# Will this change to a Trainium2 kernel pass its check?

The kernel runs 3 model parts in a row (olmo, olmoed, whisper) on the 8 cores of one Trainium2 chip. It is written with Tile and Bass and kept as a source tree under src/, which a build step joins into one file. The check builds it, runs it in the instruction-level simulator with the race detector on, and compares the outputs with a reference. The source before the change passes.

## The change

~~~diff
--- a/src/olmo/plan.py
+++ b/src/olmo/plan.py
@@ -3,15 +3,13 @@
 from src.common.types import P
 def plan(k, cfg, small):
     nc, ins, add = k.nc, k.ins, k.stream.add
-    def prompt(tb):
-        nc.sync.dma_start(out=small["x"][tb][:], in_=ins["olmo_x"][tb * P : (tb + 1) * P, :])
+    for tb in range(2):
+        nc.scalar.dma_start(out=small["x"][tb][:], in_=ins["olmo_x"][tb * P : (tb + 1) * P, :])
     load_tables(k, cfg, small["gain"], small["turn"], nc.scalar)
     nc.scalar.dma_start(out=small["g_a2"][:], in_=ins["olmo_g_a2"][:].rearrange("(p b) -> p b", b=2))
     nc.scalar.dma_start(out=small["g_m2"][:], in_=ins["olmo_g_m2"][:].rearrange("(j c) -> j c", j=8))
-    k.stream.small(lambda: prompt(0))
     add("olmo_q", shard(ins["olmo_w_q"][:, :]))
     add("olmo_k", shard(ins["olmo_w_k"][:, :]))
-    k.stream.small(lambda: prompt(1))
     add("olmo_v", shard(ins["olmo_w_v"][:, :]))
     add("olmo_o", by_head(ins["olmo_w_o"][:, :]))
     for i in range(2):
--- a/src/schedule.py
+++ b/src/schedule.py
@@ -36,7 +36,7 @@
     return out
 def olmo(k, small):
     c0, c1 = Chain(OLMO, 0), Chain(OLMO, 1)
-    k.stream.run(3)
+    k.stream.run(7)
     k.sp_pid()
     w = {n: cut(k.stream.get(f"olmo_{n}"), 16, 256) for n in "qkv"}
     with k.stage("olmo", "qkv"):
@@ -59,7 +59,6 @@
         v = [values(k, c0, h0, w["v"])]
     with k.stage("olmo", "attend"):
         attend(k, c0, qT, kT, v, rows)
-        k.stream.run(3, after=k.marks["qk_stats0"])
         w["o"] = cut(k.stream.get("olmo_o"), 16, 256)
     with k.stage("olmo", "attend1"):
         q1T, k1T = flip_both(k, c1, tq, tk)
@@ -68,7 +67,6 @@
         k.stream.forget("olmo_q", "olmo_k", "olmo_v")
     with k.stage("olmo", "proj"):
         join.send_output(k, c0, project_out(k, c0, w["o"]), small["g_a2"])
-        k.stream.run(2, after=k.marks["mixes0"])
     with k.stage("olmo", "proj1"):
         join.send_output(k, c1, project_out(k, c1, w["o"]), small["g_a2"])
         k.stream.forget("olmo_o")
@@ -76,7 +74,7 @@
         gain = k.sb("g_m2_rows", [P, 256], BF)
         spread_rows(k, gain[:], small["g_m2"][:])
         m0 = mlp.Mlp(k, c0, join.join(k, c0, xT[0]))
-        k.stream.run(12, after=k.marks["ys0"])
+        k.stream.run(13, after=k.marks["ys0"])
     with k.stage("olmo", "mlp"):
         gated.run(m0.block(0))
         m1 = mlp.Mlp(k, c1, join.join(k, c1, xT[1]))
@@ -86,9 +84,9 @@
         gated.run(m0.down())
         k.filler.add("mlp1", m1.rest(m1.block(1), m1.down()))
     with k.stage("olmo", "finish"):
-        k.fill(4000)
+        k.fill(5000)
         return finish.finish(k, c0, own[0], gain), own[1], gain
-def olmoed(k, small, x2, second):
+def olmoed(k, small, x2, memory, vec, second):
     c = Chain(OLMOED, 0)
     with k.stage("olmoed", "enter"):
         gain = k.sb("g_a_rows", [P, 256], BF)
@@ -96,7 +94,7 @@
         e_enter.send_input(k, OLMOED, x2, gain)
         tables = make_tables(k, OLMOED, small["gain"], small["turn"])
         k.exchange.gather("y0_rows0", x2[:], ROWS, j=8, i=16)
-        k.fill(6000)
+        k.fill(8000)
         hT = e_enter.receive_input(k)
         h = lambda kt: hT[:, kt]
     w = {n: cut(k.stream.get(f"olmoed_{n}"), 16, 256) for n in "qkvo"}
@@ -107,15 +105,16 @@
         qkv.send_stat(k, c, stat)
         v = values(k, c, h, w["v"])
         qT, kT = flip_both(k, c, tq, tk)
-        k.fill(1500)
+        k.fill(7000)
     with k.stage("olmoed", "attend"):
         attend(k, c, [qT], [kT], [v], rows)
         k.stream.done("olmoed_q", "olmoed_k", "olmoed_v")
-        k.fill(5000)
+        k.filler.add("memory", memory.steps(k, WHISPER, vec))
+        k.fill(8000)
     with k.stage("olmoed", "proj"):
         e_join.send_residual(k, c, project_out(k, c, w["o"]))
         k.stream.done("olmoed_o")
-        k.fill(5000)
+        k.fill(9000)
     with k.stage("olmoed", "join"):
         x1T, h2T = e_join.join(k, c, small["g_m"])
         k.filler.finish("mlp1")
@@ -188,7 +187,6 @@
             k.dve_pid()
             k.make_consts()
             x2, own, gain = olmo(k, small["olmo"])
-            k.filler.add("memory", memory.steps(k, WHISPER, vec))
-            x3 = olmoed(k, small["olmoed"], x2, lambda: second_block(k, own, gain))
+            x3 = olmoed(k, small["olmoed"], x2, memory, vec, lambda: second_block(k, own, gain))
             whisper(k, x3, memory, vec)
 
~~~

## Review

The change moves prompt loads to nc.scalar, runs seven stream transfers up front, removes two later runs, changes fill amounts and starts the memory filler inside olmoed. Which files make up src?

~~~text
$ wc -l src/*
    1 src/NAME
  206 src/build.py
   49 src/common/arena.py
   37 src/common/attention.py
   24 src/common/banks.py
   25 src/common/boxes.py
    4 src/common/chain.py
   31 src/common/consts.py
   19 src/common/exchange.py
   18 src/common/filler.py
   34 src/common/gated.py
   40 src/common/kernel.py
   20 src/common/norms.py
    4 src/common/order.py
   29 src/common/owners.py
    5 src/common/pe.py
   50 src/common/plan.py
   15 src/common/proj.py
   29 src/common/qkv.py
   27 src/common/rope.py
   18 src/common/slots.py
   45 src/common/stream.py
   10 src/common/types.py
    6 src/main.py
   53 src/olmo/buffers.py
    4 src/olmo/config.py
   12 src/olmo/enter.py
   14 src/olmo/finish.py
   24 src/olmo/join.py
   31 src/olmo/mlp.py
   22 src/olmo/plan.py
   36 src/olmoed/buffers.py
    5 src/olmoed/config.py
   21 src/olmoed/enter.py
   30 src/olmoed/experts.py
    7 src/olmoed/finish.py
   23 src/olmoed/join.py
   23 src/olmoed/plan.py
  193 src/schedule.py
   23 src/shards.py
    7 src/stages.py
   50 src/whisper/buffers.py
   12 src/whisper/config.py
   48 src/whisper/crossattn.py
   30 src/whisper/enter.py
   25 src/whisper/heads.py
   46 src/whisper/memory.py
   33 src/whisper/mlp.py
   33 src/whisper/plan.py
   28 src/whisper/residual.py
   35 src/whisper/selfattn.py
   35 src/whisper/vectors.py
 1649 total
~~~

The change edits src/schedule.py in several stages: the runs of 3, 3, 2 and 12 through the OLMo stages become 7 and 13. What order do the later stages of src/schedule.py hold?

~~~text
$ cat -n src/schedule.py | sed -n '80,159p'
80	    with k.stage("olmo", "mlp"):
81	        gated.run(m0.block(0))
82	        m1 = mlp.Mlp(k, c1, join.join(k, c1, xT[1]))
83	        own = [own_rows(k, f"x1_own{m.ch.tb}", m.x1T) for m in (m0, m1)]
84	        gated.run(m1.block(0))
85	        gated.run(m0.block(1))
86	        gated.run(m0.down())
87	        k.filler.add("mlp1", m1.rest(m1.block(1), m1.down()))
88	    with k.stage("olmo", "finish"):
89	        k.fill(4000)
90	        return finish.finish(k, c0, own[0], gain), own[1], gain
91	def olmoed(k, small, x2, second):
92	    c = Chain(OLMOED, 0)
93	    with k.stage("olmoed", "enter"):
94	        gain = k.sb("g_a_rows", [P, 256], BF)
95	        spread_rows(k, gain[:], small["g_a"][:])
96	        e_enter.send_input(k, OLMOED, x2, gain)
97	        tables = make_tables(k, OLMOED, small["gain"], small["turn"])
98	        k.exchange.gather("y0_rows0", x2[:], ROWS, j=8, i=16)
99	        k.fill(6000)
100	        hT = e_enter.receive_input(k)
101	        h = lambda kt: hT[:, kt]
102	    w = {n: cut(k.stream.get(f"olmoed_{n}"), 16, 256) for n in "qkvo"}
103	    with k.stage("olmoed", "qkv"):
104	        stat, rows = k.sb("qk_stat", [P, 2]), k.sb("k_rows", [P, P])
105	        tq = qkv.turned(k, c, 0, qkv.project(k, h, w["q"]), stat, tables)
106	        tk = qkv.turned(k, c, 1, qkv.project(k, h, w["k"]), stat, tables)
107	        qkv.send_stat(k, c, stat)
108	        v = values(k, c, h, w["v"])
109	        qT, kT = flip_both(k, c, tq, tk)
110	        k.fill(1500)
111	    with k.stage("olmoed", "attend"):
112	        attend(k, c, [qT], [kT], [v], rows)
113	        k.stream.done("olmoed_q", "olmoed_k", "olmoed_v")
114	        k.fill(5000)
115	    with k.stage("olmoed", "proj"):
116	        e_join.send_residual(k, c, project_out(k, c, w["o"]))
117	        k.stream.done("olmoed_o")
118	        k.fill(5000)
119	    with k.stage("olmoed", "join"):
120	        x1T, h2T = e_join.join(k, c, small["g_m"])
121	        k.filler.finish("mlp1")
122	    with k.stage("olmoed", "experts"):
123	        experts.experts(k, OLMOED, h2T, small["gates_bf"])
124	        x1_own = own_rows(k, "x1_own", x1T)
125	    with k.stage("olmoed", "finish"):
126	        second()
127	        k.fill(2000)
128	        return e_finish.finish(k, x1_own)
129	def second_block(k, own, gain):
130	    with k.stage("olmo", "finish1"):
131	        x2 = finish.finish(k, Chain(OLMO, 1), own, gain)
132	        k.exchange.gather("y0_rows1", x2[:], ROWS, j=8, i=16)
133	def whisper(k, x3, memory, vec):
134	    nc, outs = k.nc, k.outs
135	    with k.stage("whisper", "enter"):
136	        w_enter.send_input(k, WHISPER, x3, vec)
137	        k.exchange.gather("y1_rows", x3[:], ROWS, j=8, i=16)
138	        k.fill(5000)
139	        hT = w_enter.receive_input(k)
140	        x = k.sb("wh_x", [96, 160], BF)
141	        y1 = k.exchange.receive("y1_rows")
142	        nc.sync.dma_start(out=x[:], in_=y1[0:96, bass.ds(k.sp_pid() * 160, 160)])
143	        nc.sync.dma_start(out=outs[1][:, :], in_=y1)
144	        for tb in range(2):
145	            nc.sync.dma_start(out=outs[0][tb * P : (tb + 1) * P, :], in_=k.exchange.receive(f"y0_rows{tb}"))
146	    qk, vo, cqo = (k.stream.get(f"wh_{n}") for n in ("qk", "vo", "cqo"))
147	    with k.stage("whisper", "selfattn"):
148	        self_attention(k, WHISPER, hT, whisper_plan.head_cols(qk, 0), whisper_plan.head_cols(qk, 1), whisper_plan.head_cols(vo, 0), vec)
149	        k.fill(4000)
150	    with k.stage("whisper", "selfout"):
151	        y = heads.project_out(k, "wh_mixes1", whisper_plan.out_cols(vo), vec.row("b_o"))
152	        x1 = residual.send_residual(k, 1, y, x)
153	        k.fill(4000)
154	        hT = residual.receive_norm(k, WHISPER, 1, vec.norm("g_c"), vec.norm("b_c"))
155	        k.filler.finish("memory")
156	    with k.stage("whisper", "cross"):
157	        cross_attention(k, WHISPER, hT, whisper_plan.head_cols(cqo, 0), memory, vec)
158	    with k.stage("whisper", "crossout"):
159	        y = heads.project_out(k, "wh_mixes2", whisper_plan.out_cols(cqo), vec.row("b_co"))
~~~

The file list shows src/common/stream.py with 45 lines, which likely counts the stream runs that the change alters. What does one unit of run mean, and how do small, add, done and forget act?

~~~text
$ cat -n src/common/stream.py | sed -n '1,45p'
1	from src.common.order import wait_for
2	from src.common.types import BF, P
3	SLOTS = 16
4	SLOT = 4096
5	RUN = 1024
6	class Stream:
7	    def __init__(self, k, stack):
8	        self.k = k
9	        self.pool = stack.enter_context(k.tc.sbuf_pool(name="ring", bufs=SLOTS))
10	        self.landed = [k.tc.alloc_semaphore(f"landed{i}") for i in range(SLOTS)]
11	        self.items, self.slots, self.next, self.turn, self.gate = [], {}, 0, 0, None
12	    def add(self, name, parts):
13	        self.items.append((name, parts))
14	    def small(self, load):
15	        self.items.append((None, load))
16	    def run(self, slots, after=None):
17	        self.gate = after or self.gate
18	        while self.next < len(self.items) and (slots or self.items[self.next][0] is None):
19	            name, what = self.items[self.next]
20	            self.next += 1
21	            if name is None:
22	                what()
23	            else:
24	                self._load(name, what)
25	                slots -= 1
26	    def _load(self, name, parts):
27	        parts = parts() if callable(parts) else parts
28	        slot, sem = self.pool.tile([P, SLOT], BF, tag="slot", name=f"w_{name}"), self.landed[self.turn % SLOTS]
29	        self.turn += 1
30	        with self.k.tc.tile_critical(name=f"load_{name}", done={(sem, 16 * len(parts)): [slot]}) as section:
31	            for view, src in parts:
32	                self.k.nc.sync.dma_start(out=view(slot), in_=src, max_dma_last_dim=RUN).then_inc(sem, 16)
33	        if self.gate is not None:
34	            wait_for(self.k.tc, section, self.gate, "keeps the DMA engines free for an exchange")
35	            self.gate = None
36	        self.slots[name] = slot
37	    def get(self, name):
38	        return self.slots[name]
39	    def forget(self, *names):
40	        for name in names:
41	            del self.slots[name]
42	    def done(self, *names):
43	        for name in names:
44	            del self.slots[name]
45	            self.run(1)
~~~

The change edits src/olmo/plan.py, which queues the prompts and weights. What is the whole order of stream additions in that file?

~~~text
$ cat -n src/olmo/plan.py | sed -n '1,22p'
1	from src.common.rope import load_tables
2	from src.common.slots import by_head, columns, shard, tall
3	from src.common.types import P
4	def plan(k, cfg, small):
5	    nc, ins, add = k.nc, k.ins, k.stream.add
6	    def prompt(tb):
7	        nc.sync.dma_start(out=small["x"][tb][:], in_=ins["olmo_x"][tb * P : (tb + 1) * P, :])
8	    load_tables(k, cfg, small["gain"], small["turn"], nc.scalar)
9	    nc.scalar.dma_start(out=small["g_a2"][:], in_=ins["olmo_g_a2"][:].rearrange("(p b) -> p b", b=2))
10	    nc.scalar.dma_start(out=small["g_m2"][:], in_=ins["olmo_g_m2"][:].rearrange("(j c) -> j c", j=8))
11	    k.stream.small(lambda: prompt(0))
12	    add("olmo_q", shard(ins["olmo_w_q"][:, :]))
13	    add("olmo_k", shard(ins["olmo_w_k"][:, :]))
14	    k.stream.small(lambda: prompt(1))
15	    add("olmo_v", shard(ins["olmo_w_v"][:, :]))
16	    add("olmo_o", by_head(ins["olmo_w_o"][:, :]))
17	    for i in range(2):
18	        for w in ("gate", "up"):
19	            for h in range(2):
20	                add(f"olmo_{w}{i}{h}", columns(ins[f"olmo_w_{w}"][:, 512 * i : 512 * i + 512], 4 * h, 4))
21	    for i in range(4):
22	        add(f"olmo_down{i}", tall(ins["olmo_w_down"][:, :], 2 * i, 2))
~~~

The file list shows src/common/arena.py with 49 lines, whose name suggests memory placement. How do tiles get offsets?

~~~text
$ cat -n src/common/arena.py | sed -n '1,49p'
1	from src.common.types import BF
2	from src.stages import STAGES
3	GRAIN = 32
4	def up(n):
5	    return (n + GRAIN - 1) // GRAIN * GRAIN
6	class Buffer:
7	    def __init__(self, layer, tag, size, first, last, copies):
8	        self.key, self.size, self.copies = (layer, tag), up(size), copies
9	        self.first, self.last, self.at = STAGES.index(first), STAGES.index(last), None
10	        assert self.first <= self.last, self.key
11	    def meets(self, other):
12	        return self.first <= other.last and other.first <= self.last
13	def read_plan(layer, text):
14	    for line in text.strip().split("\n"):
15	        tag, size, first, last, *more = line.split()
16	        first, last = (s if "." in s else f"{layer}.{s}" for s in (first, last))
17	        yield Buffer(layer, tag, int(size), first, last, int(more[0]) if more else 1)
18	def place(buffers):
19	    placed = []
20	    for b in sorted(buffers, key=lambda b: (-b.size * b.copies, b.first)):
21	        b.at = 0
22	        for other in sorted((o for o in placed if b.meets(o)), key=lambda o: o.at):
23	            if b.at + b.size * b.copies <= other.at:
24	                break
25	            b.at = max(b.at, other.at + other.size * other.copies)
26	        placed.append(b)
27	    return max(b.at + b.size * b.copies for b in placed)
28	class Arena:
29	    def __init__(self, tc, stack, plans):
30	        buffers = [b for layer, text in plans.items() for b in read_plan(layer, text)]
31	        self.size = place(buffers)
32	        self.plan = {b.key: b for b in buffers}
33	        assert len(self.plan) == len(buffers), "a tag is planned twice"
34	        self.pool = stack.enter_context(tc.sbuf_pool(name="arena", bufs=1))
35	        self.count = 0
36	    def tile(self, layer, tag, shape, dtype):
37	        b = self.plan.get((layer, tag)) or self.plan[("all", tag)]
38	        size = 2 if dtype == BF else 4
39	        for n in shape[1:]:
40	            size *= n
41	        assert size <= b.size, f"{b.key}: {size} > {b.size}"
42	        self.count += 1
43	        pad = [128, b.size // (2 if dtype == BF else 4)]
44	        whole = self.pool.tile(pad, dtype, tag=f"{b.key[0]}_{tag}", offset=b.at, bufs=b.copies, name=f"{b.key[0]}_{tag}_{self.count}")
45	        flat = whole[0 : shape[0], 0 : size // (2 if dtype == BF else 4)]
46	        if len(shape) == 2:
47	            return flat
48	        names = "abcdef"[: len(shape) - 1]
49	        return flat.rearrange(f"p ({' '.join(names)}) -> p {' '.join(names)}", **{n: s for n, s in zip(names[:-1], shape[1:-1])})
~~~

The change passes memory and vec into olmoed, and the file list shows src/whisper/memory.py. Which tiles, banks and streams do the memory steps use?

~~~text
$ cat -n src/whisper/memory.py | sed -n '1,46p'
1	from src.common.slots import cut
2	from src.common.types import ALU, BF, P
3	from src.whisper.heads import PLACES
4	from src.whisper.plan import head_cols
5	class Memory:
6	    def __init__(self, k, cfg):
7	        self.keys, self.values = k.sb("wh_keys", [65, 3, cfg.frames], BF), k.sb("wh_values", [P, 12, 3, 65], BF)
8	    def steps(self, k, cfg, vec):
9	        nc = k.nc
10	        nc.gpsimd.memset(self.values[:, :, :, 64:65], 1.0)
11	        nc.gpsimd.memset(self.keys[64:65], 1.0)
12	        for ch in range(4):
13	            mem = cut(k.stream.get(f"wh_mem{ch}"), 3, 1280)
14	            w = [head_cols(k.stream.get("wh_ckv"), i) for i in range(2)]
15	            with k.stage("whisper", "memory"):
16	                memT = k.sb("wh_memT", [P, 10, 3, P], BF)
17	            for pair in range(5):
18	                with k.stage("whisper", "memory"):
19	                    self.flip(k, memT, mem, pair)
20	                yield 500
21	            k.stream.done(f"wh_mem{ch}")
22	            flat = memT[:].rearrange("p k f c -> p k (f c)")
23	            at = slice(cfg.chunk * ch, cfg.chunk * (ch + 1))
24	            for part, cols, rows in ((0, slice(0, 128), 128), (1, slice(128, 192), 64)):
25	                acc = k.ps("mm", [P, 512])[0:rows, 0 : cfg.chunk]
26	                for kt in range(10):
27	                    nc.tensor.matmul(acc, w[0][:, kt, cols], flat[:, kt], start=kt == 0, stop=kt == 9)
28	                    yield 200
29	                for h, (own, p) in enumerate(PLACES):
30	                    if p == part:
31	                        nc.vector.tensor_scalar(self.keys[0:64, h, at], acc[own], vec.column("b_ck", part)[own], None, ALU.add)
32	            for f in range(3):
33	                acc = k.ps("mm", [P, 512])[:, 0:192]
34	                for kt in range(10):
35	                    nc.tensor.matmul(acc, memT[:, kt, f], w[1][:, kt], start=kt == 0, stop=kt == 9)
36	                    yield 110
37	                nc.scalar.copy(self.values[:, 3 * ch + f, :, 0:64], acc.rearrange("p (h c) -> p h c", h=3))
38	        k.stream.done("wh_ckv")
39	    def flip(self, k, memT, mem, pair):
40	        tr = k.ps("tr", [P, 8, P], BF)
41	        for i in range(6):
42	            kt, f = 2 * pair + i // 3, i % 3
43	            cols = mem[:, f].rearrange("p (r c b) -> p r b c", c=P, b=2)[:, kt // 2, kt % 2]
44	            k.nc.tensor.transpose(tr[:, i], cols, k.consts.ident_bf[:])
45	        copy = k.nc.vector.tensor_copy if pair % 2 else k.nc.scalar.copy
46	        copy(memT[:, 2 * pair : 2 * pair + 2].rearrange("p k f c -> p (k f) c"), tr[:, 0:6])
~~~

The mlp1 filler work comes from src/olmo/mlp.py by line 87 of src/schedule.py, and the changed fills consume it earlier. What are the yield costs and the done calls in that file?

~~~text
$ cat -n src/olmo/mlp.py | sed -n '1,31p'
1	from src.common.gated import flip_hidden, gated, send_down
2	from src.common.slots import cut
3	from src.common.types import BF, P
4	class Mlp:
5	    def __init__(self, k, ch, x1T):
6	        self.k, self.ch, self.x1T = k, ch, x1T
7	        with k.stage("olmo", "mlp"):
8	            self.hid = k.sb(f"hid{ch.tb}", [P, 8, P], BF)
9	    def release(self, *names):
10	        if self.ch.tb == self.ch.cfg.nt - 1:
11	            self.k.stream.done(*(f"olmo_{n}" for n in names))
12	    def weight(self, which, i):
13	        w = [cut(self.k.stream.get(f"olmo_{which}{i}{h}"), 8, 512) for h in range(2)]
14	        return lambda kt: w[kt // 8][:, kt % 8]
15	    def block(self, i):
16	        k = self.k
17	        rows = yield from gated(k, lambda kt: self.x1T[:, kt], self.weight("gate", i), self.weight("up", i), 0.5)
18	        self.release(*(f"{w}{i}{h}" for w in ("gate", "up") for h in range(2)))
19	        yield 300
20	        flip_hidden(k, self.hid[:, 4 * i : 4 * i + 4], rows)
21	        yield 300
22	    def down(self):
23	        k, tb = self.k, self.ch.tb
24	        with k.stage("olmo", "down"):
25	            part = k.sb(f"part{tb}", [P, 2048], BF)
26	        w = [cut(k.stream.get(f"olmo_down{u}"), 2, 2048) for u in range(4)]
27	        yield from send_down(k, f"parts{tb}", part, self.hid, lambda kt: w[kt // 2][:, kt % 2], 8)
28	        self.release(*(f"down{u}" for u in range(4)))
29	    def rest(self, *parts):
30	        for p in parts:
31	            yield from p
~~~

Line 81 of src/schedule.py runs gated blocks, whose code src/common/gated.py likely holds. What costs do those blocks yield?

~~~text
$ cat -n src/common/gated.py | sed -n '1,34p'
1	from src.common.types import ACT, ALU, BF, P
2	WIDE = 263
3	def product(k, out, pairs):
4	    pairs = list(pairs)
5	    for i, (lhs, rhs) in enumerate(pairs):
6	        k.nc.tensor.matmul(out, lhs, rhs, start=i == 0, stop=i == len(pairs) - 1)
7	        yield WIDE
8	def gated(k, hT, gate, up, half):
9	    nc = k.nc
10	    acc = []
11	    for w in (gate, up):
12	        acc.append(k.ps("mm", [P, 512]))
13	        yield from product(k, acc[-1][:], ((hT(kt), w(kt)) for kt in range(16)))
14	    th, a, hid = k.sb("th", [P, 512]), k.sb("ga", [P, 512]), k.sb("hid_rows", [P, 512], BF)
15	    nc.scalar.activation(th[:], acc[0][:], ACT.Tanh, scale=0.5)
16	    nc.vector.scalar_tensor_tensor(a[:], th[:], 1.0, acc[0][:], ALU.add, ALU.mult)
17	    nc.vector.scalar_tensor_tensor(hid[:], a[:], half, acc[1][:], ALU.mult, ALU.mult)
18	    return hid
19	def flip_hidden(k, out, hid):
20	    tr = k.ps("tr", [P, 8, P], BF)
21	    for i in range(4):
22	        k.nc.tensor.transpose(tr[:, i], hid[:, i * P : (i + 1) * P], k.consts.ident_bf[:])
23	    k.nc.scalar.copy(out, tr[:, 0:4])
24	def send_down(k, name, part, hid, w, kts):
25	    nc = k.nc
26	    for n in range(4):
27	        cols = slice(512 * n, 512 * n + 512)
28	        y = k.ps("mm", [P, 512])
29	        yield from product(k, y[:], ((hid[:, kt], w(kt)[:, cols]) for kt in range(kts)))
30	        (nc.vector.tensor_copy if n % 2 else nc.scalar.copy)(part[:, cols], y[:])
31	        k.exchange.scatter(name, part[:, cols], "R (S i) c -> S (R i) c", at=k.exchange.inbox[name][:, cols])
32	def run(steps):
33	    for _ in steps:
34	        pass
~~~

The ring order after the OLMo items depends on the next plans, and the file list shows src/olmoed/plan.py. Which streamed items does that plan add?

~~~text
$ cat -n src/olmoed/plan.py | sed -n '1,23p'
1	from src.common.rope import load_tables
2	from src.common.slots import by_head, rows, shard, tall
3	from src.common.types import P
4	def plan_attention(k, cfg, small):
5	    ins, add = k.ins, k.stream.add
6	    def gains():
7	        load_tables(k, cfg, small["gain"], small["turn"], k.nc.sync)
8	        k.nc.sync.dma_start(out=small["g_a"][:], in_=ins["olmoed_g_a"][:].rearrange("(j c) -> j c", j=8))
9	        k.nc.sync.dma_start(out=small["g_m"][:].rearrange("p (r b) -> p r b", b=2), in_=ins["olmoed_g_m"][:].rearrange("(r p b) -> p r b", p=P, b=2))
10	        k.nc.sync.dma_start(out=small["gates_bf"][:], in_=ins["olmoed_gates"][:, :])
11	    k.stream.small(gains)
12	    for n in ("q", "k", "v"):
13	        add(f"olmoed_{n}", shard(ins[f"olmoed_w_{n}"][:, :]))
14	    add("olmoed_o", by_head(ins["olmoed_w_o"][:, :]))
15	def plan_experts(k, cfg):
16	    ins, add = k.ins, k.stream.add
17	    for e in range(cfg.experts):
18	        for w in ("gate", "up"):
19	            for h in range(2):
20	                add(f"olmoed_{w}{e}{h}", rows(ins[f"olmoed_w_{w}"][e], 4 * h, 4, 512))
21	    for e in range(cfg.experts):
22	        for h in range(2):
23	            add(f"olmoed_down{e}{h}", tall(ins["olmoed_w_down"][e], 2 * h, 2))
~~~

The change can start memory in olmoed.attend. The hazards are shared arena bytes, landed semaphore reuse, slot order and the ys0 gate. Which olmoed tiles end at attend?

~~~text
$ cat -n src/olmoed/buffers.py | sed -n '1,36p'
1	BUFFERS = """
2	rope_gain 1024 all.first enter
3	rope_turn 256 all.first enter
4	g_a 512 all.first enter
5	g_a_rows 512 enter enter
6	g_m 32 all.first join
7	gates_bf 32 all.first experts
8	rope_same 2048 enter qkv
9	rope_other 2048 enter qkv
10	in_part 32 enter enter
11	in_base 32 enter enter
12	in_root 32 enter enter
13	h_own 512 enter enter
14	hT_own 512 enter qkv
15	x2T_own 512 enter qkv
16	h_flat 4096 enter qkv
17	qk_stat 32 qkv qkv
18	k_rows 512 qkv attend
19	turned0 512 qkv qkv
20	turned1 512 qkv qkv
21	v 512 qkv attend
22	qT 512 qkv attend
23	kT 512 qkv attend
24	qk_scale 32 attend attend
25	pT 512 attend attend
26	mix 512 attend proj
27	x1_cols 512 proj join
28	y_sq 512 proj join
29	y_sum 32 proj join
30	h2T 4096 join experts
31	gates 32 experts experts
32	hid 4096 experts experts
33	part 4096 experts finish
34	x1_own 512 experts finish
35	x3_own 512 finish whisper.selfattn
36	"""
~~~

src/common/arena.py places larger buffers first. What are the sizes and lifetimes of the OLMo tiles?

~~~text
$ cat -n src/olmo/buffers.py | sed -n '1,53p'
1	BUFFERS = """
2	x_nat0 4096 all.first qkv
3	x_nat1 4096 all.first qkv
4	rope_gain 1024 all.first qkv
5	rope_turn 512 all.first qkv
6	g_a2 32 all.first proj1
7	g_m2 512 all.first join
8	g_m2_rows 512 join olmoed.finish
9	xT0 4096 qkv join
10	xT1 4096 qkv mlp
11	rope_same 4096 qkv qkv1
12	rope_other 4096 qkv qkv1
13	qk_stat0 32 qkv qkv
14	qk_stat1 32 qkv qkv1
15	k_rows 1024 qkv attend1
16	turned00 512 qkv qkv
17	turned10 512 qkv qkv
18	turned01 512 qkv1 attend1
19	turned11 512 qkv1 attend1
20	v0 512 qkv1 attend1
21	v1 512 attend attend1
22	qT0 512 qkv attend
23	kT0 512 qkv attend1
24	qT1 512 attend attend1
25	kT1 512 attend attend1
26	qk_scale0 32 attend attend
27	qk_scale1 32 attend1 attend1
28	pT0 512 attend attend
29	pT1 1024 attend1 attend1
30	mix0 512 attend proj
31	mix1 512 attend1 proj1
32	y_sq0 512 proj proj1
33	y_own0 512 proj join
34	y_sum0 32 proj join
35	y_sq1 512 proj1 join
36	y_own1 512 proj1 mlp
37	y_sum1 32 proj1 mlp
38	scaled 1024 join mlp 2
39	x1T0 4096 join join1
40	x1T1 4096 mlp olmoed.attend
41	hid0 2048 mlp finish
42	hid1 2048 mlp olmoed.proj
43	part0 4096 mlp olmoed.enter
44	part1 4096 olmoed.qkv olmoed.join
45	x1_own0 512 mlp finish
46	x1_own1 512 mlp olmoed.finish
47	z_part 32 finish olmoed.finish 2
48	z_base 32 finish olmoed.finish 2
49	z_root 32 finish olmoed.finish 2
50	z_scaled 1024 finish olmoed.finish
51	x2_own0 512 finish olmoed.qkv
52	x2_own1 512 olmoed.finish whisper.enter
53	"""
~~~

The change alters the fill amounts, and with them where the mlp1 and memory steps run. Where does every fill stand in src?

~~~text
$ grep -rnE 'fill\(|filler|marks\[' src
src/olmoed/enter.py:7:    k.fill(1000)
src/olmoed/enter.py:11:    k.fill(1500)
src/whisper/selfattn.py:26:    k.fill(1000)
src/whisper/enter.py:17:    k.fill(1000)
src/whisper/enter.py:22:    k.fill(1000)
src/schedule.py:62:        k.stream.run(3, after=k.marks["qk_stats0"])
src/schedule.py:71:        k.stream.run(2, after=k.marks["mixes0"])
src/schedule.py:79:        k.stream.run(12, after=k.marks["ys0"])
src/schedule.py:87:        k.filler.add("mlp1", m1.rest(m1.block(1), m1.down()))
src/schedule.py:89:        k.fill(4000)
src/schedule.py:99:        k.fill(6000)
src/schedule.py:110:        k.fill(1500)
src/schedule.py:114:        k.fill(5000)
src/schedule.py:118:        k.fill(5000)
src/schedule.py:121:        k.filler.finish("mlp1")
src/schedule.py:127:        k.fill(2000)
src/schedule.py:138:        k.fill(5000)
src/schedule.py:149:        k.fill(4000)
src/schedule.py:153:        k.fill(4000)
src/schedule.py:155:        k.filler.finish("memory")
src/schedule.py:191:            k.filler.add("memory", memory.steps(k, WHISPER, vec))
src/common/proj.py:8:        k.marks[f"mixes{ch.sfx}"] = accumulate(k.nc, y[:, b], ((cols[:, h, b], mixes[:, h // 2, h % 2]) for h in range(16)))
src/common/filler.py:8:    def fill(self, ns):
src/common/filler.py:18:            self.fill(1)
src/common/qkv.py:24:    k.marks[f"qk_stats{ch.sfx}"] = nc.vector.tensor_reduce(total[:], stats.rearrange("p r c -> p c r"), axis=AX, op=ALU.add)
src/common/kernel.py:6:from src.common.filler import Filler
src/common/kernel.py:16:        self.filler, self.marks = Filler(), {}
src/common/kernel.py:39:    def fill(self, ns):
src/common/kernel.py:40:        self.filler.fill(ns)
src/olmo/finish.py:7:    k.fill(1000)
src/olmo/finish.py:9:    k.fill(1000)
src/olmo/join.py:22:        k.marks[f"ys{ch.tb}"] = nc.vector.tensor_tensor(scaled[:], ys[:, at], rows[:].unsqueeze(1).to_broadcast([P, 4, P]), ALU.mult)
~~~

Landed-semaphore reuse and the bodies of src/whisper/vectors.py and src/olmo/finish.py stay unread. The open question is whether the changed kernel runs clean.

## Verdict

1. Stream: 3+3+2+12 and 7+13 both load 20 slots; forget frees four before line 79, so at most 16 are live. up01 now carries the ys0 gate; join of c0 stands before block(0), so likely no cycle.
2. mlp1 costs 32*263+600+32*263=17432. Old fills stop at down step 23 in olmoed.enter and finish it in attend; new fills drain it in enter. In both, part1 is first written after down step 8, inside line 99's fill. h_flat, hT_own and x2T_own are planned for olmoed.qkv as part1 is, so their bytes differ.
3. Memory first runs in the attend fill in both versions.
4. Weightiest risk, open: turn 35 reuses the semaphore of turn 19, olmoed_o, before its read. By the fill sums the old order did so too; Tile likely orders the sections. Likely passes.

Forecast: passes.

## The check

~~~text
tile_stack_olmo_olmoed_whisper.py: 50 modules, 1490 lines
Relative error of output 0 in the simulator: 5.199e-03
Relative error of output 1 in the simulator: 6.082e-03
Relative error of output 2 in the simulator: 7.084e-03
1 passed
~~~

## What the pass rests on

The changed kernel passed with relative errors of 5.199e-03, 6.082e-03 and 7.084e-03, so the open semaphore reuse did no harm in this run. Tiles of memory are planned from olmoed.proj, and mlp1 now drains before the fill of 7000. Does placing the memory addition before that fill, ahead of attend, stop the build?

The place of filler.add("memory") after attend lets the last uses of v, qT, kT and k_rows stand before the first memory write. wh_keys, wh_values and wh_memT are planned from olmoed.proj, so the arena may give them bytes of tiles that end at olmoed.attend. With the addition ahead of k.fill(7000), memory writes come before those uses in the fixed engine order. Writes wait for attend, attend waits behind memory, and Tile's scheduler should report a deadlock at the build.

~~~diff
--- a/src/schedule.py
+++ b/src/schedule.py
@@ -105,11 +105,11 @@
         qkv.send_stat(k, c, stat)
         v = values(k, c, h, w["v"])
         qT, kT = flip_both(k, c, tq, tk)
+        k.filler.add("memory", memory.steps(k, WHISPER, vec))
         k.fill(7000)
     with k.stage("olmoed", "attend"):
         attend(k, c, [qT], [kT], [v], rows)
         k.stream.done("olmoed_q", "olmoed_k", "olmoed_v")
-        k.filler.add("memory", memory.steps(k, WHISPER, vec))
         k.fill(8000)
     with k.stage("olmoed", "proj"):
         e_join.send_residual(k, c, project_out(k, c, w["o"]))
~~~

Likely a deadlock at the build: Tile's scheduler should stop with instructions or tile slots of olmoed attend and of the memory tiles waiting on each other, and no core should run.

~~~text
tile_stack_olmo_olmoed_whisper.py: 50 modules, 1490 lines
E   concourse.bass_interp.DeadlockException: Deadlock detected!
E   Tile w_olmoed_up20_1527 (needed by I-3165, InstRemoteWaitInc from src/common/stream.py:30) is waiting for a slot of tag 'slot' of pool 'ring' (bufs=16); all of that tag's slots are held by w_olmoed_gate00_1147, w_olmoed_gate01_1155, w_olmoed_gate10_1251, w_olmoed_gate11_1259, w_olmoed_gate20_1511, w_olmoed_gate21_1519, w_olmoed_o_778, w_olmoed_up00_1163, w_olmoed_up01_1243, w_olmoed_up10_1267, w_olmoed_up11_1413, w_wh_ckv_933, w_wh_mem0_941, w_wh_mem1_948, w_wh_mem2_955, w_wh_mem3_1140.
E   Tile whisper_wh_memT_191_1367 (needed by I-1376, InstTensorCopy from src/whisper/memory.py:46) is waiting for a slot of tag 'whisper_wh_memT' of pool 'arena' (bufs=1); live tiles on the bytes of that tag's free slots: olmoed_kT_190_1355, olmoed_qT_189_1354, olmoed_v_188_1335.
E   Tile tr_71_1387 (needed by I-1388, InstMatmult from src/whisper/memory.py:44) is waiting for a slot of tag 'tr' of pool 'banks' (bufs=2); all of that tag's slots are held by tr_69_1369, tr_70_1378.
E   If the tiles on a line above must be live at the same time, raise bufs= for their tag or give some of them another tag.
E   If tiles on the same bytes must be live at the same time, give one of them other bytes, for example with offset= or a larger ring window.
Core 0 deadlocked waiting for tile slot w_olmoed_up20_1527 (space=SB, bytes=1048576, tag=Some("slot_ring_101")) in I-3165
Core 0 deadlocked waiting for tile slot whisper_wh_memT_191_1367 (space=SB, bytes=983040, tag=Some("whisper_wh_memT_arena_95")) in I-1376
Core 0 deadlocked waiting for tile slot tr_71_1387 (space=PSUM, bytes=262144, tag=Some("tr_banks_98")) in I-1388
Core 0 deadlocked waiting for tile slot whisper_wh_memT_191_1367 (space=SB, bytes=983040, tag=Some("whisper_wh_memT_arena_95")) in I-1385
(cores stuck: [0]; every core's waits and its program are in check.log)
1 failed
~~~

## Why

In src/schedule.py the changed kernel adds the memory filler only after attend(), so wh_memT is first written behind attend's uses of v, qT and kT. By the fill sums mlp1 is already drained before k.fill(7000), so adding memory ahead of that fill starts it there at once, ahead of attend(). That try stopped at the build: whisper_wh_memT waited for bytes held by olmoed_kT, olmoed_qT and olmoed_v. The message shows this overlap; the runs do not isolate the moved prompt loads, the ys0 gate or the reuse of the landed semaphores.

In the source before the change, by the fill sums, the remaining mlp1 steps kept memory behind attend() too. Carry away: the kernel held where the first memory step followed attend's uses of v, qT and kT, and failed where it preceded them.

Read before the verdict: src/schedule.py:80-159, src/common/stream.py:1-45, src/olmo/plan.py:1-22, src/common/arena.py:1-49, src/whisper/memory.py:1-46, src/olmo/mlp.py:1-31, src/common/gated.py:1-34, src/olmoed/plan.py:1-23, src/olmoed/buffers.py:1-36, src/olmo/buffers.py:1-53.
